# Will this change to a Trainium2 kernel pass its check?

The kernel runs 3 model parts in a row (fnetl, yuan, dsdec) on the 8 cores of one Trainium2 chip. It is written with Tile and Bass and kept as a source tree under src/, which a build step joins into one file. The check builds it, runs it in the instruction-level simulator with the race detector on, and compares the outputs with a reference. The source before the change passes.

## The change

~~~diff
--- a/src/common/plan.py
+++ b/src/common/plan.py
@@ -149,8 +149,8 @@
     "Y2T": ("W8", 0, (128, 8, 24, 2), bf),
     "SG3": ("W9", 0, (128, 6, 24), bf),
     "GT3": ("W2", 0, (128, 2, 6, 24), f32),
-    "FR0": ("F", 0, (128, 8, 192), bf),
-    "FR1": ("F", 3072, (128, 8, 192), bf),
+    "FR0": ("B", 0, (128, 8, 192), bf),
+    "FR1": ("B", 3072, (128, 8, 192), bf),
     "FS0": ("W9", 576, (128, 8, 24), bf),
     "FS1": ("W9", 960, (128, 8, 24), bf),
     "HID3": ("W9", 1344, (128, 6, 24), bf),
--- a/src/dsdec/stage_attend.py
+++ b/src/dsdec/stage_attend.py
@@ -32,21 +32,22 @@
     return kit.pe.tick(ins)
 def new_score(kit):
     nc, a, pe = kit.nc, kit.arena, kit.pe
-    for b in range(MINE):
-        for k in range(KC + 1):
+    for k in range(KC + 1):
+        for b in range(MINE):
             rows = 128 if k < KC else 64
             out = a.bank(2, 1)[32 * b : 32 * b + 32, :]
             ins = nc.tensor.matmul(out, a["QP"][:rows, k, b, :], a["LNT"][:rows, k, b : b + 1], start=k == 0, stop=k == KC)
     return pe.tick(ins)
-def softmax(kit, counts):
+def maximum(kit, i, count):
+    kit.pe.hold(kit.nc.vector, count)
+    bank = kit.arena.bank(i, 512 if i < 2 else 1, rows=ROWS)
+    kit.dve.tick(kit.nc.vector.tensor_reduce(kit.arena["STAT"][:ROWS, 16 + i : 17 + i], bank, AX.X, ALU.max))
+def softmax(kit):
     nc, a, pe, act, dve = kit.nc, kit.arena, kit.pe, kit.act, kit.dve
     stat = a["STAT"]
     top, total = stat[:ROWS, 16:19], stat[:ROWS, 24:27]
     low, whole, rate = (stat[:ROWS, 32 + j : 33 + j] for j in range(3))
     banks = [a.bank(0, 512, rows=ROWS), a.bank(1, 512, rows=ROWS), a.bank(2, 1, rows=ROWS)]
-    for i, bank in enumerate(banks):
-        pe.hold(nc.vector, counts[i])
-        dve.tick(nc.vector.tensor_reduce(top[:, i : i + 1], bank, AX.X, ALU.max))
     dve.chain()
     dve.hold(nc.scalar, dve.tick(nc.vector.tensor_reduce(low, top, AX.X, ALU.max, negate=True)))
     done = []
@@ -99,19 +100,26 @@
         made = new_token.key_column(kit, 7)
         for line, count in placed:
             line.hold(nc.tensor, count)
-        counts = [scores(kit, 0)]
+        s.ends(pe, a["GQ"])
+        counts = [scores(kit, half) for half in range(2)]
+        s.ends(pe, *a.get(*(f"{name}{b}" for name in ("LATT", "ROTT") for b in range(MINE))))
+        pe.hold(nc.gpsimd, counts[1])
+        kit.pool.chain()
+        for part in range(2):
+            kit.pool.tick(nc.gpsimd.memset(a[f"FR{part}"][:], 0.0))
+        s.ends(kit.pool, *a.get("FR0", "FR1"))
+        maximum(kit, 0, counts[0])
         turned = new_token.turned(kit, made, 7, 3)
-        counts.append(scores(kit, 1))
+        maximum(kit, 1, counts[1])
         dve.hold(nc.tensor, turned)
-        counts.append(new_score(kit))
-        done, fresh, rate = softmax(kit, counts)
+        maximum(kit, 2, new_score(kit))
+        done, fresh, rate = softmax(kit)
         pe.hold(nc.scalar, context(kit, done, fresh))
         dve.hold(nc.scalar)
         act.tick(nc.scalar.mul(a["CTX"][:ROWS, :], a.bank(6, 512, rows=ROWS), rate))
         s.ends(act, a["CTX"])
         s.last()
-        s.ends(pe, *a.get(*(f"{name}{b}" for name in ("LATT", "ROTT") for b in range(MINE))))
-        s.ends(pe, *a.get("QP", "GQ", "CB", "LNB", "M3", "KT", "LNT", "PR", "PD", "PRT", "LAT0", "LAT1", "LAT2"))
+        s.ends(pe, *a.get("QP", "CB", "LNB", "M3", "KT", "LNT", "PR", "PD", "PRT", "LAT0", "LAT1", "LAT2"))
         s.ends(act, *a.get("QP", "DR", "STAT", "EPS", "PR", "PRT"))
         s.ends(dve, *a.get("QP", "KT", "LNB", "GCR", "LNT", "STAT", "PR", "PD", "PRT", "CB"))
         s.ends_all(pe, act, dve)
--- a/src/dsdec/stage_out.py
+++ b/src/dsdec/stage_out.py
@@ -5,9 +5,6 @@
     nc, a, pe, act, dve = kit.nc, kit.arena, kit.pe, kit.act, kit.dve
     with kit.section("dsdec_out") as s:
         kit.stream.feed(until="WD3:0", after=(kit.pool, kit.pool.tick(nc.gpsimd.nop())))
-        nc.vector.memset(a["FR0"][:], 0.0)
-        dve.tick(nc.vector.memset(a["FR1"][:], 0.0))
-        s.ends(dve, *a.get("FR0", "FR1"))
         turned = a.bank(2, 2 * KC * B, dtype=mybir.dt.bfloat16).rearrange("p (h k t) -> p h k t", h=2, k=KC)
         for head in range(2):
             for k in range(KC):
--- a/src/fnetl/stage_ffn.py
+++ b/src/fnetl/stage_ffn.py
@@ -8,6 +8,7 @@
 ALL = 8 * HALF
 BIAS_BANK = 7
 EVEN_BANKS, AHEAD = (5, 6, 7, 0, 1, 2, 3, 4), 6
+FIRST_FOLDS = 4
 def residual(kit):
     nc, a, dve, pool = kit.nc, kit.arena, kit.dve, kit.pool
     both = a["STAT"][:, 0:KD]
@@ -101,11 +102,10 @@
 def even_down(kit):
     a, pe, act, dve = kit.arena, kit.pe, kit.act, kit.dve
     with kit.section("fnetl_even_down") as s:
-        folds = FoldHalves(kit, ("WQ", range(KD)))
-        folds.steps(2)
-        down(kit, s, EVEN, EVEN_BANKS, made=AHEAD, meanwhile=lambda m: folds.steps(2))
+        down(kit, s, EVEN, EVEN_BANKS, made=AHEAD)
         kit.stream.feed(until="LAT2", after=(pe, 1))
         s.ends_all(pe, act, dve)
+        FoldHalves(kit, ("WQ", range(FIRST_FOLDS, KD))).steps(KD)
         s.last()
         s.ends(pe, *a.get("H1", "WD1"))
         s.ends(act, *a.get("WQ", "FOLD", "YGA"))
--- a/src/fnetl/stage_norm.py
+++ b/src/fnetl/stage_norm.py
@@ -4,6 +4,7 @@
 from src.fnetl import stage_ffn
 from src.fnetl.config import EVEN, HALF, KD, ODD, ROWS, part_of
 from src.yuan import enter
+from src.yuan.prepare import FoldHalves
 HALVES = (slice(0, 4 * HALF), slice(4 * HALF, 8 * HALF))
 def summed(kit, s, part, place, banks):
     for h, bank in enumerate(banks):
@@ -17,11 +18,15 @@
         count, rate = norm.centered(kit, full, banks, sums, vec(kit, "fnetl_g_b0"), tokens=HALF, meanwhile=lambda: stage_ffn.even_down_ahead(kit, 0, 4))
         act.hold(nc.vector, count)
         dve.chain()
-        enter.run(kit, s, a["CV"][:, :, :HALF], rate, a.bank(4, HALF), lambda: stage_ffn.even_down_ahead(kit, 4, stage_ffn.AHEAD))
+        folds = FoldHalves(kit, ("WQ", range(stage_ffn.FIRST_FOLDS)))
+        def meanwhile():
+            stage_ffn.even_down_ahead(kit, 4, stage_ffn.AHEAD)
+            folds.steps(stage_ffn.FIRST_FOLDS)
+        enter.run(kit, s, a["CV"][:, :, :HALF], rate, a.bank(4, HALF), meanwhile)
         s.last()
         s.ends(pe, *a.get("CB", "IDF", "X1R", "VB", "SQ", "SQ2", "ONES_B", "H1", "WD1"))
-        s.ends(act, *a.get("VB", "VS", "CV", "SQ", "LNR", "Y0T", "EPS", "SQ2"))
-        s.ends(dve, *a.get("VB", "VS", "CV", "LNR", "Y0T", "VECB"))
+        s.ends(act, *a.get("VB", "VS", "CV", "SQ", "LNR", "Y0T", "EPS", "SQ2", "WQ", "FOLD", "YGA"))
+        s.ends(dve, *a.get("VB", "VS", "CV", "LNR", "Y0T", "VECB", "WQ", "FOLD", "YGA"))
         s.ends_all(pe, act, dve)
 def even(kit):
     nc, a, pe, act, dve = kit.nc, kit.arena, kit.pe, kit.act, kit.dve
--- a/src/schedule.py
+++ b/src/schedule.py
@@ -65,15 +65,16 @@
         exchange.start(sums[1])
         exchange.arrive()
         stage_norm.even(kit)
-        yuan_norm.first(kit)
+        yuan_norm.run(kit, 0)
         exchange.start(inputs[0])
         stage_norm.even_scaled(kit)
         stage_cache.turn(kit, 2, (4, 7, 5, 6))
-        stage_norm.rows(kit, 3)
-        yuan_norm.second(kit)
-        exchange.start(inputs[1], gather(a["LNR"][:, 80:120], a["RATE"][:]))
+        stage_norm.rows(kit, 0)
+        yuan_norm.run(kit, 1)
+        exchange.start(inputs[1])
         exchange.arrive(1)
-        yuan_ffn.first(kit)
+        yuan_ffn.first(kit, lambda s: yuan_norm.rates(kit, s))
+        exchange.start(gather(a["LNR"][:, 80:120], a["RATE"][:]))
         exchange.arrive()
     send(rows_to_root(kit, 0, a["Y0R"][:80, :], lambda rows: rows))
     store(kit, kit.nc.gpsimd, 0)
@@ -90,12 +91,13 @@
     stage_cache.turn(kit, 1, (1, 2, 3, 6, 7))
     stage_attend.run(kit)
     kit.tc.no_sync_barrier()
-    send(*(scatter_rows(a["CTX"][32 * b : 32 * b + 16, :], a["GC"][8 * b : 8 * b + 8]) for b in range(3)))
-    stage_out.run(kit)
+    contexts = [scatter_rows(a["CTX"][32 * b : 32 * b + 16, :], a["GC"][8 * b : 8 * b + 8]) for b in range(3)]
     rows = rows_to_root(kit, 1, a["Y1R"][:], lambda rows: rows.rearrange("t (h f) -> (t h) f", h=2))
     sums = [to_root(flat(a[f"FS{h}"]), a[f"FR{h}"][:], lambda r, h=h: a[f"FR{h}"][:, r, :], own=False) for h in range(2)]
     products = [gather(flat(a[f"OS{h}"]), a[f"GO{h}"][:]) for h in range(2)]
-    with kit.exchange.over(*a.get("GO0", "GO1"), rows.dst, *(part.dst for part in sums)):
+    with kit.exchange.over(*(part.dst for part in (*contexts, *products, rows, *sums))):
+        send(*contexts)
+        stage_out.run(kit)
         kit.exchange.start(*products)
         stage_finish.run(kit)
         send(rows)
--- a/src/yuan/enter.py
+++ b/src/yuan/enter.py
@@ -16,8 +16,9 @@
     s.at(dve.sem, sent, [a["ZR"]])
     dve.hold(nc.scalar, made)
     act.hold(nc.tensor, act.tick(nc.scalar.activation(squares, z, ACTF.Square)))
-    pe.hold(nc.scalar, pe.tick(norm.column_sum(kit, total, squares)))
+    summed = pe.tick(norm.column_sum(kit, total, squares))
     meanwhile()
+    pe.hold(nc.scalar, summed)
     norm.inverse_rms(kit, total, ROWS, 1024, place=a["LNZ"])
     s.ends(act, a["LNZ"])
 
--- a/src/yuan/stage_ffn.py
+++ b/src/yuan/stage_ffn.py
@@ -3,7 +3,7 @@
 from src.common.layout import cols
 from src.yuan.config import FT, KD, LATE, ROWS, T
 SILU, MULT = mybir.ActivationFunctionType.Silu, mybir.AluOpType.mult
-BANKS = ((0, 1), (2, 3), (4, 5), (6, 7))
+BANKS = ((4, 5), (6, 7), (0, 1), (2, 3))
 SHORT = FT[-1][1]
 def outputs(kit, m):
     count, up_from = FT[m][1], 64 if FT[m][1] <= 64 else 0
@@ -21,18 +21,23 @@
                     start=quarter == 0 and k == 0, stop=quarter == 3 and k == at + per - 1,
                 )
     return ins
-def first(kit):
+def first(kit, meanwhile):
     pe = kit.pe
     with kit.section("yuan_ffn_first") as s:
         for m in range(4):
+            if m == 2:
+                kit.act.hold(kit.nc.tensor)
             ins = products(kit, m, 0, 1)
             if m == 0:
                 pe.hold(kit.nc.sync, pe.tick(ins))
+                uses = meanwhile(s)
         pe.hold(kit.nc.gpsimd, pe.tick(ins))
         kit.pool.tick(kit.nc.gpsimd.nop())
         s.last()
         s.ends(pe, *kit.arena.get("IN0", "GATE0", "UP0"))
-        s.ends_all(pe)
+        for line, names in uses.items():
+            s.ends(line, *kit.arena.get(*names))
+        s.ends_all(*uses)
 def run(kit, aside):
     nc, a, pe, act, dve = kit.nc, kit.arena, kit.pe, kit.act, kit.dve
     with kit.section("yuan_ffn") as s:
@@ -83,7 +88,7 @@
             s.ends(dve, a[f"P24{part}"])
         dve.hold(nc.tensor, made[2])
         kit.stream.hold(nc.tensor, "WDN")
-        evacuate.by_receiver(kit, s, KD, (4, 5, 6, 7, 0, 1, 2, 3), product, per_part=8, tokens=ROWS, after_part=last_rows)
+        evacuate.by_receiver(kit, s, KD, (0, 1, 2, 3, 4, 5, 6, 7), product, per_part=8, tokens=ROWS, after_part=last_rows)
         s.last()
         s.ends(pe, *a.get("HID", "WDN"))
         s.ends(act, a["SG"])
--- a/src/yuan/stage_norm.py
+++ b/src/yuan/stage_norm.py
@@ -3,42 +3,30 @@
 from src.common.constants import LAST, vec
 from src.yuan.config import D, KZ, LATE, ROWS
 ACTF, ALU = mybir.ActivationFunctionType, mybir.AluOpType
-TOTAL = 2
-def half(kit, s, part):
+BANKS, TOTAL = (2, 3), 1
+def run(kit, part):
     nc, a, pe, act, dve = kit.nc, kit.arena, kit.pe, kit.act, kit.dve
-    fold.start(kit, part, a["ZR"][:])
-    full, m = fold.receive(kit, s, f"SUM{part}", part), slice(KZ * part, KZ * part + KZ)
-    bank = a.bank(part, 320).rearrange("p (m t) -> p m t", m=KZ)
-    pe.hold(nc.vector, full)
-    scaled = dve.tick(nc.vector.tensor_tensor(a[f"H2T{part}"][:], bank, norm.along(vec(kit, "yuan_g_m", KZ * part, KZ), ROWS), ALU.mult))
-    s.ends(dve, a[f"H2T{part}"])
-    dve.hold(nc.scalar, scaled)
-    squared = act.tick(nc.scalar.activation(a["SQ2"][:, m, :], bank, ACTF.Square))
-    act.hold(nc.vector, squared)
-    dve.tick(nc.vector.tensor_copy(a["X2"][:, m, :], bank))
-    act.hold(nc.tensor, squared)
-    return norm.column_sum(kit, a.bank(TOTAL, ROWS), a["SQ2"][:, m, :], first=part == 0, last=part == 1)
-def first(kit):
-    a, pe, act, dve = kit.arena, kit.pe, kit.act, kit.dve
-    with kit.section("yuan_norm_first") as s:
-        pe.tick(half(kit, s, 0))
+    with kit.section(f"yuan_norm{part}") as s:
+        fold.start(kit, BANKS[part], a["ZR"][:])
+        full, m = fold.receive(kit, s, f"SUM{part}", BANKS[part]), slice(KZ * part, KZ * part + KZ)
+        bank = a.bank(BANKS[part], 320).rearrange("p (m t) -> p m t", m=KZ)
+        pe.hold(nc.vector, full)
+        scaled = dve.tick(nc.vector.tensor_tensor(a[f"H2T{part}"][:], bank, norm.along(vec(kit, "yuan_g_m", KZ * part, KZ), ROWS), ALU.mult))
+        s.ends(dve, a[f"H2T{part}"])
+        dve.hold(nc.scalar, scaled)
+        act.hold(nc.vector, act.tick(nc.scalar.activation(a["SQ2"][:, m, :], bank, ACTF.Square)))
+        dve.tick(nc.vector.tensor_copy(a["X2"][:, m, :], bank))
         s.last()
-        s.ends(pe, *a.get("ZR", "SQ2", "ONES_B", "CB"))
+        s.ends(pe, *a.get("ZR", "CB"))
         s.ends(act, a["SQ2"])
         s.ends(dve, *a.get("X2", "VECB"))
         s.ends_all(pe, act, dve)
-def second(kit):
+def rates(kit, s):
     nc, a, pe, act, dve = kit.nc, kit.arena, kit.pe, kit.act, kit.dve
-    with kit.section("yuan_norm") as s:
-        pe.hold(nc.scalar, pe.tick(half(kit, s, 1)))
-        norm.inverse_rms(kit, a.bank(TOTAL, ROWS), ROWS, D)
-        s.ends(act, a["LNR"])
-        nc.scalar.preload_act_table(ACTF.Silu)
-        dve.chain()
-        dve.tick(nc.vector.tensor_scalar_mul(a["XM"][:], a["X2"][:, :, LATE:], a["MASKS"][:, LAST : LAST + 1]))
-        s.last()
-        s.ends(pe, *a.get("ZR", "SQ2", "ONES_B", "CB"))
-        s.ends(act, *a.get("SQ2", "EPS"))
-        s.ends(dve, *a.get("XM", "MASKS", "X2", "VECB"))
-        s.ends_all(pe, act, dve)
+    pe.hold(nc.scalar, pe.tick(norm.column_sum(kit, a.bank(TOTAL, ROWS), a["SQ2"][:])))
+    norm.inverse_rms(kit, a.bank(TOTAL, ROWS), ROWS, D)
+    s.ends(act, a["LNR"])
+    nc.scalar.preload_act_table(ACTF.Silu)
+    dve.tick(nc.vector.tensor_scalar_mul(a["XM"][:], a["X2"][:, :, LATE:], a["MASKS"][:, LAST : LAST + 1]))
+    return {pe: ("SQ2", "ONES_B"), act: ("EPS",), dve: ("XM", "MASKS", "X2")}
 
~~~

## Review

Nothing has been printed yet; the diff moves the yuan RMS work into a function that yuan_ffn.first runs between its products, and reorders BANKS. Which PSUM banks do products(kit, m, ...) write for each m, and what does each section of src/yuan/stage_ffn.py hold and end on before the change?

~~~text
$ cat -n src/yuan/stage_ffn.py | sed -n '1,75p'
1	from concourse import mybir
2	from src.common import evacuate, norm
3	from src.common.layout import cols
4	from src.yuan.config import FT, KD, LATE, ROWS, T
5	SILU, MULT = mybir.ActivationFunctionType.Silu, mybir.AluOpType.mult
6	BANKS = ((0, 1), (2, 3), (4, 5), (6, 7))
7	SHORT = FT[-1][1]
8	def outputs(kit, m):
9	    count, up_from = FT[m][1], 64 if FT[m][1] <= 64 else 0
10	    gate, up = (kit.arena.bank(bank, T) for bank in BANKS[m % 4])
11	    return gate[:count, :], up[up_from : up_from + count, :]
12	def products(kit, m, *quarters):
13	    a, (first, count), per = kit.arena, FT[m], KD // 4
14	    for quarter in quarters:
15	        half, at = quarter // 2, per * (quarter % 2)
16	        got = a[f"IN{half}"][:].rearrange("p r (k t) -> p r k t", k=KD // 2)
17	        for k in range(at, at + per):
18	            for out, name in zip(outputs(kit, m), ("GATE", "UP")):
19	                ins = kit.nc.tensor.matmul(
20	                    out, a[f"{name}{half}"][:, k, first : first + count], got[:, :, k, :],
21	                    start=quarter == 0 and k == 0, stop=quarter == 3 and k == at + per - 1,
22	                )
23	    return ins
24	def first(kit):
25	    pe = kit.pe
26	    with kit.section("yuan_ffn_first") as s:
27	        for m in range(4):
28	            ins = products(kit, m, 0, 1)
29	            if m == 0:
30	                pe.hold(kit.nc.sync, pe.tick(ins))
31	        pe.hold(kit.nc.gpsimd, pe.tick(ins))
32	        kit.pool.tick(kit.nc.gpsimd.nop())
33	        s.last()
34	        s.ends(pe, *kit.arena.get("IN0", "GATE0", "UP0"))
35	        s.ends_all(pe)
36	def run(kit, aside):
37	    nc, a, pe, act, dve = kit.nc, kit.arena, kit.pe, kit.act, kit.dve
38	    with kit.section("yuan_ffn") as s:
39	        made = []
40	        kit.stream.aside(nc.scalar, aside, 0)
41	        kit.stream.feed(until="GCR")
42	        kit.stream.hold(nc.tensor, "GATE1:0", "UP1:0")
43	        for m in range(4):
44	            products(kit, m, 2)
45	        kit.stream.hold(nc.tensor, "GATE1:1", "UP1:1")
46	        for m, (_, count) in enumerate(FT):
47	            if m >= 4:
48	                dve.hold(nc.tensor, made[m - 4])
49	                products(kit, m, 0, 1, 2)
50	            full = pe.tick(products(kit, m, 3))
51	            (gate, up), scaled, gated = outputs(kit, m), a["GT"][:count, m % 2], a["SG"][:count, m % 2, :]
52	            pe.hold(nc.vector, full)
53	            rate = a["RATE"][:count].rearrange("p r t -> p (r t)")
54	            over = dve.tick(nc.vector.tensor_tensor(scaled[:, 0, :], gate, rate, MULT))
55	            dve.tick(nc.vector.tensor_tensor(scaled[:, 1, :], up, rate, MULT))
56	            dve.hold(nc.scalar, over)
57	            act.hold(nc.vector, act.tick(nc.scalar.activation(gated, scaled[:, 0, :], SILU)))
58	            dve.chain()
59	            if m == len(FT) - 1:
60	                nc.vector.tensor_tensor(a["HID"][64 : 64 + count, m, :], gated, scaled[:, 1, :], MULT)
61	            made.append(dve.tick(nc.vector.tensor_tensor(a["HID"][:count, m, :], gated, scaled[:, 1, :], MULT)))
62	        s.ends(act, a["GT"])
63	        s.ends(dve, *a.get("GT", "RATE"))
64	        s.ends(pe, *a.get("IN0", "IN1", "GATE0", "UP0", "GATE1", "UP1"))
65	        nc.scalar.preload_act_table_set(norm.TABLES)
66	        def product(blocks, outs):
67	            for m, out in zip(blocks, outs):
68	                for k in range(len(FT) - 1):
69	                    if m == 0:
70	                        dve.hold(nc.tensor, made[k])
71	                    nc.tensor.matmul(out, a["WDN"][:, k, cols(m)], a["HID"][:, k, :], start=k == 0, stop=False)
72	            if blocks[0] == 0:
73	                dve.hold(nc.tensor, made[-1])
74	            return [
75	                nc.tensor.matmul(out, a["WDN"][half, len(FT) - 1, cols(m)], a["HID"][half, len(FT) - 1, :], start=False, stop=True)
~~~

The lines show outputs taking bank pairs from BANKS[m % 4]: with the new BANKS, m=2 writes banks 0 and 1, so it meets TOTAL = 1 of the moved column sum, and m=3 writes banks 2 and 3, which yuan_norm run reads. The diff calls norm.inverse_rms: which engine reads the total bank there, and does that read tick act?

~~~text
$ cat -n src/common/norm.py | sed -n '1,60p'
1	from concourse import mybir
2	ACTF, ALU = mybir.ActivationFunctionType, mybir.AluOpType
3	TABLES = "natural_log_exp_and_others"
4	def over(ap, blocks):
5	    return ap.unsqueeze(1).to_broadcast([ap.shape[0], blocks, ap.shape[1]])
6	def along(ap, tokens):
7	    return ap.unsqueeze(2).to_broadcast([ap.shape[0], ap.shape[1], tokens])
8	def column_sum(kit, total, src, *, first=True, last=True):
9	    blocks = src.shape[1]
10	    for m in range(blocks):
11	        ins = kit.nc.tensor.matmul(total, kit.arena["ONES_B"][:], src[:, m, :], start=first and m == 0, stop=last and m == blocks - 1)
12	    return ins
13	def inverse_rms(kit, total, tokens, width, rows=128, place=None):
14	    nc, act, lnr = kit.nc, kit.act, place or kit.arena["LNR"]
15	    second = lnr.shape[1] // 2
16	    log, rate = lnr[:rows, :tokens], lnr[:rows, second : second + tokens]
17	    act.tick(nc.scalar.activation(log, total, ACTF.Ln, bias=kit.arena["EPS"][:rows], scale=1.0 / width))
18	    act.chain()
19	    return act.tick(nc.scalar.activation(rate, log, ACTF.Exp, scale=-0.5)), rate
20	def centered(kit, full, banks, sums, gain, *, tokens, width=1024, places=("VB", "VS", "CV", "SQ"), rates=None, meanwhile=None):
21	    nc, a, pe, act, dve = kit.nc, kit.arena, kit.pe, kit.act, kit.dve
22	    vb, vs, cv, sq = a.get(*places)
23	    half = lambda t, h: t[:, 4 * h : 4 * h + 4, :tokens]
24	    def out(line, copy, to, h):
25	        step = 4 // len(banks[h])
26	        for i, bank in enumerate(banks[h]):
27	            at = 4 * h + step * i
28	            ins = copy(to[:, at : at + step, :tokens], bank.rearrange("p (m t) -> p m t", m=step))
29	        return line.tick(ins)
30	    pe.hold(nc.scalar, full[0])
31	    low = out(act, nc.scalar.copy, vb, 0)
32	    moved = out(act, nc.scalar.copy, vs, 0)
33	    pe.hold(nc.vector, full[1])
34	    high = out(dve, nc.vector.tensor_copy, vb, 1)
35	    out(dve, nc.vector.tensor_copy, vs, 1)
36	    act.hold(nc.tensor, low)
37	    column_sum(kit, sums[0], half(vb, 0), last=False)
38	    dve.hold(nc.tensor, high)
39	    pe.hold(nc.vector, pe.tick(column_sum(kit, sums[0], half(vb, 1), first=False)))
40	    act.hold(nc.vector, moved)
41	    dve.chain()
42	    for h in range(2):
43	        minus = nc.vector.scalar_tensor_tensor(half(cv, h), over(sums[0], 4), -1.0 / width, half(vs, h), ALU.mult, ALU.add)
44	        dve.hold(nc.scalar, dve.tick(minus))
45	        act.hold(nc.tensor, act.tick(nc.scalar.activation(half(sq, h), half(cv, h), ACTF.Square)))
46	        ins = column_sum(kit, sums[1], half(sq, h), first=h == 0, last=h == 1)
47	    pe.hold(nc.scalar, pe.tick(ins))
48	    if meanwhile:
49	        meanwhile()
50	    for h in range(2):
51	        act.hold(nc.vector, act.n - 1 + h)
52	        dve.tick(nc.vector.tensor_tensor(half(cv, h), half(cv, h), along(gain[:, 4 * h : 4 * h + 4], tokens), ALU.mult))
53	    return inverse_rms(kit, sums[1], tokens, width, place=rates)
~~~

inverse_rms in src/common/norm.py lines 17-19 reads total in a ticked scalar activation and then ticks the Exp behind chain, so a later act.hold on the tensor engine would cover both. The diff also reorders src/schedule.py: what runs between yuan_norm part 0, part 1, exchange.start and yuan_ffn.first, and what is live across exchange.over there?

~~~text
$ cat -n src/schedule.py | sed -n '1,80p'
1	from src.common.exchange import gather, scatter, scatter_rows, scatter_tokens, to_partner, to_root
2	from src.common.kit import Kit
3	from src.dsdec import config as dsdec_config
4	from src.dsdec import loads as dsdec_loads
5	from src.dsdec import stage_attend, stage_cache, stage_out, stage_queries
6	from src.dsdec import stage_ffn as dsdec_ffn
7	from src.dsdec import stage_finish as dsdec_finish
8	from src.fnetl import config as fnetl_config
9	from src.fnetl import loads as fnetl_loads
10	from src.fnetl import stage_ffn, stage_norm, stage_rows
11	from src.yuan import config as yuan_config
12	from src.yuan import loads as yuan_loads
13	from src.yuan import prepare, stage_attention, stage_finish
14	from src.yuan import stage_ffn as yuan_ffn
15	from src.yuan import stage_norm as yuan_norm
16	def spec():
17	    return {**fnetl_config.SPEC, **yuan_config.SPEC, **dsdec_config.SPEC}
18	def flat(t):
19	    return t[:].rearrange("p m t -> p (m t)")
20	def run(tc, ins, outs):
21	    kit = Kit(tc, ins, outs)
22	    kit.stream.plan(
23	        fnetl_loads.plan(kit), yuan_loads.plan(kit), yuan_loads.gate_up(kit, 0)[2:], dsdec_loads.sequence(kit, 2),
24	        yuan_loads.gate_up(kit, 1), yuan_loads.down(kit), dsdec_loads.first(kit), dsdec_loads.rest(kit),
25	    )
26	    fnetl(kit)
27	    yuan(kit)
28	    dsdec(kit)
29	    assert not kit.stream.pending, kit.stream.pending[0].key
30	def halves(kit, name):
31	    return (gather(flat(kit.arena[f"{name}{part}"]), kit.arena[f"IN{part}"][:]) for part in range(2))
32	def scatter_parts(kit):
33	    return (scatter(kit.arena[f"OUT{part}"][:], kit.arena[f"SUM{part}"][:]) for part in range(2))
34	def rows_to_root(kit, i, src, each):
35	    rows = kit.rows[i][:, :]
36	    return to_root(src, rows, lambda r: each(rows[r * rows.shape[0] // 8 : (r + 1) * rows.shape[0] // 8, :]))
37	def store(kit, engine, i):
38	    for _ in kit.exchange.on_root([engine.engine]):
39	        engine.dma_start(kit.outs[i][:, :], kit.rows[i][:, :])
40	def fnetl(kit):
41	    a, exchange = kit.arena, kit.exchange
42	    stage_rows.partial(kit)
43	    exchange.send(to_partner(lambda rank: a["PS"][:, 1 - rank % 2], a["PX"][:]))
44	    stage_rows.run(kit)
45	    with exchange.over(*a.get("IN0", "IN1")):
46	        odd, even = halves(kit, "X1B")
47	        exchange.send(odd)
48	        stage_ffn.odd(kit)
49	        exchange.send(even)
50	    with exchange.over(*a.get("SUM0", "GZ", "RATEZ", "SUME")):
51	        exchange.send(scatter(a["OUT0"][:], a["SUM0"][:]))
52	        stage_ffn.even_up(kit)
53	        prepare.turn_angles(kit, (2, 3))
54	        stage_norm.run(kit)
55	        exchange.send(gather(flat(a["ZR"]), a["GZ"][:]), gather(a["LNZ"][:, 40:80], a["RATEZ"][:]))
56	        stage_ffn.even_down(kit)
57	        exchange.send(scatter(a["OUT1"][:], a["SUME"][:]))
58	def yuan(kit):
59	    a, exchange, send = kit.arena, kit.exchange, kit.exchange.send
60	    with exchange.over(*a.get("SUM0", "SUM1", "IN0", "IN1", "RATE")):
61	        sums, inputs = [list(parts) for parts in (scatter_parts(kit), halves(kit, "H2T"))]
62	        stage_attention.run(kit)
63	        exchange.start(sums[0])
64	        exchange.arrive(block=True)
65	        exchange.start(sums[1])
66	        exchange.arrive()
67	        stage_norm.even(kit)
68	        yuan_norm.first(kit)
69	        exchange.start(inputs[0])
70	        stage_norm.even_scaled(kit)
71	        stage_cache.turn(kit, 2, (4, 7, 5, 6))
72	        stage_norm.rows(kit, 3)
73	        yuan_norm.second(kit)
74	        exchange.start(inputs[1], gather(a["LNR"][:, 80:120], a["RATE"][:]))
75	        exchange.arrive(1)
76	        yuan_ffn.first(kit)
77	        exchange.arrive()
78	    send(rows_to_root(kit, 0, a["Y0R"][:80, :], lambda rows: rows))
79	    store(kit, kit.nc.gpsimd, 0)
80	    yuan_ffn.run(kit, dsdec_loads.keys(kit))
~~~

That same look leaves open how a section orders itself, because the diff uses s.ends, s.last, s.ends_all, hold, tick, chain and bank without defining them. In which files and lines are section, ends, ends_all, last, hold, tick, chain, arrive, over and start defined in src?

~~~text
$ grep -rnE 'def (section|ends|ends_all|last|hold|tick|chain|arrive|over|start|at|bank|get|__getitem__|feed|receive|steps|send|even_down_ahead|down|scores|turned|context|key_column|rows)\b|class ' src
src/common/norm.py:4:def over(ap, blocks):
src/common/section.py:1:class Section:
src/common/section.py:13:    def ends(self, line, *tensors):
src/common/section.py:15:    def ends_all(self, *lines):
src/common/section.py:18:    def at(self, sem, value, tensors):
src/common/section.py:20:    def last(self):
src/common/kit.py:6:class Kit:
src/common/kit.py:19:    def section(self, name):
src/common/arena.py:5:class Arena:
src/common/arena.py:18:    def __getitem__(self, name):
src/common/arena.py:28:    def get(self, *names):
src/common/arena.py:30:    def bank(self, i, cols, *, rows=128, at=0, dtype=mybir.dt.float32):
src/common/lines.py:1:class Line:
src/common/lines.py:6:    def tick(self, instruction):
src/common/lines.py:10:    def hold(self, engine, count=None):
src/common/lines.py:12:    def chain(self):
src/common/stream.py:7:class Stream:
src/common/stream.py:22:    def feed(self, size=None, *, until=None, after=None):
src/common/stream.py:37:    def start(self, load):
src/common/stream.py:54:    def hold(self, engine, *keys):
src/common/fold.py:4:def start(kit, bank, residual):
src/common/fold.py:7:def receive(kit, s, place, bank, *, first=False, cols=slice(0, 320), last=True):
src/common/exchange.py:7:class Part(NamedTuple):
src/common/exchange.py:28:class Exchange:
src/common/exchange.py:32:    def over(self, *outs, rooted=False):
src/common/exchange.py:39:    def send(self, *parts):
src/common/exchange.py:49:    def start(self, *parts):
src/common/exchange.py:55:    def arrive(self, count=None, *, block=False):
src/build.py:43:class Module:
src/build.py:112:            self.edit(n.lineno, line.index(n.name.encode(), line.index(b"class " if isinstance(n, ast.ClassDef) else b"def ", n.col_offset) + 4), n.name, self.prefix + n.name)
src/fnetl/stage_ffn.py:59:def down(kit, s, part, banks, filled=None, made=0, meanwhile=None):
src/fnetl/stage_ffn.py:97:def even_down_ahead(kit, first, last):
src/fnetl/stage_norm.py:43:def rows(kit, bank):
src/dsdec/stage_ffn.py:57:        def down(part, ks):
src/dsdec/stage_attend.py:24:def scores(kit, half):
src/dsdec/stage_attend.py:63:def context(kit, done, fresh):
src/dsdec/stage_queries.py:8:class Queries:
src/dsdec/new_token.py:26:def key_column(kit, bank):
src/dsdec/new_token.py:32:def turned(kit, made, turned_bank, key_bank):
src/yuan/project.py:8:class Projection:
(44 lines in all)
~~~

The old schedule lines 60-77 run yuan_norm around stage_norm calls and start IN1 and RATE together before arrive(1); the grep puts over, start and arrive at lines 32-55 of src/common/exchange.py. What does arrive count, does over forbid a send inside it, and would contexts and products share a semaphore once dsdec opens over first?

~~~text
$ cat -n src/common/exchange.py | sed -n '1,80p'
1	from contextlib import contextmanager
2	from typing import NamedTuple
3	from concourse import bass, mybir
4	from concourse.libnrt import PhysicalAddress, get_dma_mask_from_physical, logical_to_physical_core_id
5	CORES = [list(range(8))]
6	ARMS = 128
7	class Part(NamedTuple):
8	    src: object
9	    dst: object
10	    form: dict
11	    slot: object = None
12	    own: bool = True
13	    pair: bool = False
14	    def direct(self):
15	        return self.pair or self.slot is not None
16	def gather(src, dst):
17	    return Part(src, dst, dict(repeat="R p f -> S p R f"))
18	def scatter(src, dst):
19	    return Part(src, dst, dict(rearrange="R p S f -> S p R f"))
20	def scatter_tokens(src, dst):
21	    return Part(src, dst, dict(rearrange="R (S b) c -> S (b R) c"))
22	def scatter_rows(src, dst):
23	    return Part(src, dst, dict(rearrange="R (S h) c -> S R h c"))
24	def to_root(src, dst, slot, own=True):
25	    return Part(src, dst, {}, slot, own)
26	def to_partner(src, dst):
27	    return Part(src, dst, {}, pair=True)
28	class Exchange:
29	    def __init__(self, tc):
30	        self.tc, self.opened, self.sems, self.under_way = tc, None, [], []
31	    @contextmanager
32	    def over(self, *outs, rooted=False):
33	        outs = [out if isinstance(out, bass.AP) else out[:] for out in outs]
34	        with self.tc.collective(replica_groups=CORES, shared_outs=outs, sems=len(outs), alternate_barrier_sems=rooted) as cc:
35	            self.opened, self.sems = cc, list(cc.sems)
36	            yield
37	            assert not self.sems and not self.under_way, f"{len(self.sems)} sends are missing"
38	            self.opened = None
39	    def send(self, *parts):
40	        direct = [part for part in parts if part.direct()]
41	        if not self.opened:
42	            with self.over(*(part.dst for part in parts), rooted=len(direct) == len(parts)):
43	                return self.send(*parts)
44	        self.start(*(part for part in parts if not part.direct()))
45	        self.arrive(block=bool(direct))
46	        if direct:
47	            self._point_to_point([(part, self.sems.pop(0)) for part in direct])
48	        self.tc.no_sync_barrier()
49	    def start(self, *parts):
50	        for part in parts:
51	            arrived = self.sems.pop(0)
52	            step = self.opened.remote_dma_broadcast_einops(part.dst, part.src, remote_sem=arrived, **part.form)
53	            self.under_way.append((part.dst, arrived, step))
54	        self.tc.no_sync_barrier()
55	    def arrive(self, count=None, *, block=False):
56	        now, self.under_way = self.under_way[:count], self.under_way[count:] if count else []
57	        for dst, arrived, step in now:
58	            self.opened.wait_inc(arrived, step, acquire=[dst], block_collective=block)
59	    def _point_to_point(self, parts):
60	        cc = self.opened
61	        for arm in self.tc.SwitchCoreId([mybir.EngineType.Pool], n=ARMS):
62	            rank = rank_of(arm)
63	            for part, arrived in parts:
64	                to = core_of(arm, rank ^ 1 if part.pair else 0)
65	                if part.pair or rank or part.own:
66	                    src, dst = (part.src(rank), part.dst) if part.pair else (part.src, part.slot(rank))
67	                    engines = get_dma_mask_from_physical(int(arm), to.phys)
68	                    cc.remote_dma(dst, src, remote_sem=arrived, pid=to.pnc, routing_id=to.rid, dma_engine_mask=engines)
69	            for part, arrived in parts:
70	                senders = [rank ^ 1] if part.pair else [] if rank else range(0 if part.own else 1, 8)
71	                if senders:
72	                    masks = [get_dma_mask_from_physical(core_of(arm, r).phys, int(arm)) for r in senders]
73	                    cc.wait_inc(arrived, sum(mask.bit_count() for mask in masks), acquire=[part.dst])
74	    def on_root(self, engines):
75	        for arm in self.tc.SwitchCoreId(engines, n=ARMS):
76	            if rank_of(arm) == 0:
77	                yield arm
78	def rank_of(arm):
79	    return arm.logical % 8
80	def core_of(arm, rank):
~~~

exchange.py lines 49-58 show that arrive(1) takes the first started part and that each part pops its own semaphore, so contexts and products stay apart when over lists contexts first. The diff moves FR0 and FR1 to region B at 0 and 3072: which tiles of src lie in regions B and F, at what offsets and shapes?

~~~text
$ grep -rnE '\("(B|F)", |^    "?(B|F)"?: |"(LATT|ROTT|GQ|CTX|GC|LNR|RATE|SQ2|X2|XM|H2T0|H2T1|IN0|GATE0|UP0|SUM0|SUM1|YGA|FOLD|WQ|ZR)": ' src/common/plan.py
6:    "B": 32768,
9:    "F": 27648,
29:    "YGA": ("K", 2272, (128, 16), f32),
36:    "LNR": ("K", 4320, (128, 160), f32),
58:    "FOLD": ("H", 0, (128, 4, 256), bf),
71:    "SUM0": ("H", 2048, (128, 8, 320), bf),
72:    "SUM1": ("H", 7168, (128, 8, 320), bf),
75:    "IN0": ("IN", 0, (128, 8, 320), bf),
77:    "GATE0": ("A", 0, (128, 8, 688), bf),
78:    "UP0": ("A", 11008, (128, 8, 688), bf),
81:    "WQ": ("B", 0, (128, 16, 256), bf),
82:    "WK": ("B", 8192, (128, 16, 256), bf),
83:    "WV": ("B", 16384, (128, 16, 256), bf),
84:    "WO": ("B", 24576, (128, 2, 2048), bf),
86:    "ZR": ("W12", 0, (128, 8, 40), bf),
99:    "X2": ("W1", 0, (128, 16, 40), f32),
101:    "RATE": ("W7", 0, (128, 8, 40), f32),
102:    "SQ2": ("W2", 2560, (128, 16, 40), bf),
103:    "H2T0": ("W2", 3840, (128, 8, 40), bf),
104:    "H2T1": ("W2", 4480, (128, 8, 40), bf),
109:    "XM": ("W11", 0, (128, 16, 24), bf),
114:    "LATT0": ("B", 0, (128, 4, 1024), bf),
115:    "LATT1": ("B", 8192, (128, 4, 1024), bf),
116:    "LATT2": ("B", 16384, (128, 4, 1024), bf),
117:    "ROTT0": ("B", 24576, (128, 1024), bf),
118:    "ROTT1": ("B", 26624, (128, 1024), bf),
119:    "ROTT2": ("B", 28672, (128, 1024), bf),
122:    "LAT0": ("F", 0, (128, 8, 512), bf),
123:    "LAT1": ("F", 8192, (128, 8, 512), bf),
124:    "LAT2": ("F", 16384, (128, 8, 512), bf),
125:    "ROT0": ("F", 24576, (128, 8, 64), bf),
126:    "ROT1": ("F", 25600, (128, 8, 64), bf),
127:    "ROT2": ("F", 26624, (128, 8, 64), bf),
130:    "WUKT": ("B", 30720, (128, 2, 512), bf),
146:    "CTX": ("W6", 3808, (128, 512), bf),
152:    "FR0": ("F", 0, (128, 8, 192), bf),
153:    "FR1": ("F", 3072, (128, 8, 192), bf),
160:    "GQ": ("OUT", 2464, (24, 1224), bf),
162:    "GC": ("OUT", 6144, (24, 2, 512), bf),
~~~

plan.py puts FR0 and FR1 (3072 bytes a partition each) into bytes 0 to 6143 of B, inside LATT0 at B 0, LATT and ROTT fill B up to byte 30719 and WUKT the rest; GQ sits at OUT 2464. Hazards: the gpsimd memset against LATT0 readers, and the earlier ends of GQ. Which engine reads LATT and GQ last in stage_attend.py?

~~~text
$ cat -n src/dsdec/stage_attend.py | sed -n '1,80p'
1	from concourse import mybir
2	from src.common.constants import BLOCKS
3	from src.dsdec import new_token
4	from src.dsdec.config import B, HEAD_ROW, KC, MINE, TILES
5	ACTF, ALU, AX, BF = mybir.ActivationFunctionType, mybir.AluOpType, mybir.AxisListType, mybir.dt.bfloat16
6	ROWS = 96
7	def place_queries(kit, banks):
8	    nc, a, pe, act, dve = kit.nc, kit.arena, kit.pe, kit.act, kit.dve
9	    out = []
10	    for head in range(2):
11	        turned = a.bank(banks[head], (KC + 1) * B, dtype=BF).rearrange("p (k t) -> p k t", t=B)
12	        for k in range(KC + 1):
13	            rows = 128 if k < KC else 64
14	            first = HEAD_ROW * head + 128 * k
15	            ins = nc.tensor.transpose(turned[:rows, k, :], a["GQ"][:, first : first + rows], a["CB"][:B, :B])
16	        line, engine = (act, nc.scalar) if head else (dve, nc.vector)
17	        copy = nc.scalar.copy if head else nc.vector.tensor_copy
18	        pe.hold(engine, pe.tick(ins))
19	        place = a["QP"][:, :, :, 0:16].rearrange("p k b (r h) -> p k b r h", h=2)[:, :, :, :, head]
20	        copy(place[:, 0:KC], turned[:, 0:KC, :].rearrange("p k (b r) -> p k b r", b=MINE))
21	        last = copy(place[:64, KC], turned[:64, KC, :].rearrange("p (b r) -> p b r", b=MINE))
22	        out.append((line, line.tick(last)))
23	    return out
24	def scores(kit, half):
25	    nc, a = kit.nc, kit.arena
26	    cols = slice(512 * half, 512 * half + 512)
27	    for k in range(KC + 1):
28	        for b in range(MINE):
29	            q, keys = (a["QP"][:, k, b, :], a[f"LATT{b}"][:, k, cols]) if k < KC else (a["QP"][:64, k, b, :], a[f"ROTT{b}"][:64, cols])
30	            out = a.bank(half, 512)[32 * b : 32 * b + 32, :]
31	            ins = nc.tensor.matmul(out, q, keys, start=k == 0, stop=k == KC)
32	    return kit.pe.tick(ins)
33	def new_score(kit):
34	    nc, a, pe = kit.nc, kit.arena, kit.pe
35	    for b in range(MINE):
36	        for k in range(KC + 1):
37	            rows = 128 if k < KC else 64
38	            out = a.bank(2, 1)[32 * b : 32 * b + 32, :]
39	            ins = nc.tensor.matmul(out, a["QP"][:rows, k, b, :], a["LNT"][:rows, k, b : b + 1], start=k == 0, stop=k == KC)
40	    return pe.tick(ins)
41	def softmax(kit, counts):
42	    nc, a, pe, act, dve = kit.nc, kit.arena, kit.pe, kit.act, kit.dve
43	    stat = a["STAT"]
44	    top, total = stat[:ROWS, 16:19], stat[:ROWS, 24:27]
45	    low, whole, rate = (stat[:ROWS, 32 + j : 33 + j] for j in range(3))
46	    banks = [a.bank(0, 512, rows=ROWS), a.bank(1, 512, rows=ROWS), a.bank(2, 1, rows=ROWS)]
47	    for i, bank in enumerate(banks):
48	        pe.hold(nc.vector, counts[i])
49	        dve.tick(nc.vector.tensor_reduce(top[:, i : i + 1], bank, AX.X, ALU.max))
50	    dve.chain()
51	    dve.hold(nc.scalar, dve.tick(nc.vector.tensor_reduce(low, top, AX.X, ALU.max, negate=True)))
52	    done = []
53	    for i, bank in enumerate(banks):
54	        cols = slice(512 * i, 512 * i + 512) if i < 2 else slice(1024, 1025)
55	        ins = nc.scalar.activation(a["PR"][:ROWS, cols], bank, ACTF.Exp, bias=low, accum_out=total[:, i : i + 1])
56	        done.append(act.tick(ins))
57	    act.hold(nc.vector, done[2])
58	    dve.tick(nc.vector.tensor_reduce(whole, total, AX.X, ALU.add))
59	    dve.chain()
60	    dve.tick(nc.vector.reciprocal(rate, whole))
61	    fresh = dve.tick(nc.vector.tensor_scalar_mul(a["PD"][:ROWS, :], a["CB"][:ROWS, BLOCKS : BLOCKS + 3], a["PR"][:ROWS, 1024:1025]))
62	    return done, fresh, rate
63	def context(kit, done, fresh):
64	    nc, a, pe, act, dve = kit.nc, kit.arena, kit.pe, kit.act, kit.dve
65	    ident, prt = a["CB"], a["PRT"]
66	    moved = []
67	    for half in range(2):
68	        act.hold(nc.tensor, done[half])
69	        turned = a.bank(3 + half, 4 * ROWS, dtype=BF)
70	        for t in range(4):
71	            at = 128 * (4 * half + t)
72	            ins = nc.tensor.transpose(turned[:, ROWS * t : ROWS * t + ROWS], a["PR"][:ROWS, at : at + 128], ident[:ROWS, :ROWS])
73	        line, engine = (act, nc.scalar) if half else (dve, nc.vector)
74	        copy = nc.scalar.copy if half else nc.vector.tensor_copy
75	        pe.hold(engine, pe.tick(ins))
76	        moved.append((line, line.tick(copy(prt[:, 4 * half : 4 * half + 4, :].rearrange("p t r -> p (t r)"), turned))))
77	    dve.hold(nc.tensor, fresh)
78	    last = a.bank(5, ROWS, rows=MINE, dtype=BF)
79	    pe.hold(nc.vector, pe.tick(nc.tensor.transpose(last, a["PD"][:ROWS, :], ident[:ROWS, :ROWS])))
80	    moved.append((dve, dve.tick(nc.vector.tensor_copy(prt[:MINE, TILES, :], last))))
~~~

Lines 15 and 29 show PE reading GQ in place_queries and LATT, ROTT in scores; context reads PR and PRT, and what follows line 80 is unseen. Whether the pool memset may follow on counts[1] alone depends on sections. What do ends, ends_all, last and the section's closing guarantee in src/common/section.py, and which semaphores does it register?

~~~text
$ cat -n src/common/section.py | sed -n '1,60p'
1	class Section:
2	    def __init__(self, kit, name):
3	        self.kit, self.done = kit, {}
4	        self.guard = kit.tc.tile_critical(name=name, done=self.done)
5	    def __enter__(self):
6	        for line in self.kit.lines:
7	            line.n = 0
8	        self.kit.arena.touched.clear()
9	        self.kit.arena.used.clear()
10	        self.kit.stream.enter(self)
11	        self.guard.__enter__()
12	        return self
13	    def ends(self, line, *tensors):
14	        self.at(line.sem, line.n, tensors)
15	    def ends_all(self, *lines):
16	        for line in lines:
17	            self.ends(line, *(self.kit.arena.banks[i] for i in sorted(self.kit.arena.touched)))
18	    def at(self, sem, value, tensors):
19	        self.done.setdefault((sem, value), []).extend(t[:] for t in tensors)
20	    def last(self):
21	        for line in self.kit.lines:
22	            if line.n:
23	                line.chain()
24	                line.tick(line.engine.nop())
25	                self.at(line.sem, line.n, ())
26	    def __exit__(self, *exc):
27	        self.kit.stream.close()
28	        listed = {t.name for tensors in self.done.values() for t in tensors}
29	        missing = {name for name in self.kit.arena.used if self.kit.arena.placed[name].name not in listed}
30	        assert exc[0] or not missing, f"done= leaves out {sorted(missing)}: the section would drain"
31	        for line in self.kit.lines:
32	            assert exc[0] or not line.n or (line.sem, line.n) in self.done, "last() is missing"
33	        return self.guard.__exit__(*exc)
~~~

section.py lines 6-7 and 20-25 show that counts restart at 0 per section and that last chains and ticks a nop for each used line. New hazard from the diff: SQ2 of part 0 must now survive the stage_norm and stage_cache sections until rates sums it. Who names SQ2 in src, and what shares regions W2, H (FOLD) and OUT (GC, GQ)?

~~~text
$ grep -rnE '"SQ2"|^    "\w+": \("(W2|H|OUT)",|"GO[01]":|class FoldHalves' src
src/common/plan.py:58:    "FOLD": ("H", 0, (128, 4, 256), bf),
src/common/plan.py:60:    "CV": ("W2", 0, (128, 8, 80), f32),
src/common/plan.py:61:    "SQ": ("W2", 2560, (128, 8, 80), bf),
src/common/plan.py:62:    "X1B0": ("W2", 3840, (128, 8, 40), bf),
src/common/plan.py:63:    "X1B1": ("W2", 4480, (128, 8, 40), bf),
src/common/plan.py:71:    "SUM0": ("H", 2048, (128, 8, 320), bf),
src/common/plan.py:72:    "SUM1": ("H", 7168, (128, 8, 320), bf),
src/common/plan.py:73:    "OUT0": ("OUT", 0, (128, 8, 320), bf),
src/common/plan.py:74:    "OUT1": ("OUT", 5120, (128, 8, 320), bf),
src/common/plan.py:100:    "GT": ("W2", 0, (128, 2, 2, 320), bf),
src/common/plan.py:102:    "SQ2": ("W2", 2560, (128, 16, 40), bf),
src/common/plan.py:103:    "H2T0": ("W2", 3840, (128, 8, 40), bf),
src/common/plan.py:104:    "H2T1": ("W2", 4480, (128, 8, 40), bf),
src/common/plan.py:128:    "WUK": ("H", 0, (128, 4, 256), bf),
src/common/plan.py:129:    "WUV": ("H", 2048, (128, 4, 256), bf),
src/common/plan.py:131:    "WO3": ("H", 4096, (128, 2, 2048), bf),
src/common/plan.py:132:    "GX0": ("W2", 0, (128, 8, 192), bf),
src/common/plan.py:133:    "GX1": ("W2", 3072, (128, 8, 192), bf),
src/common/plan.py:135:    "GO0": ("OUT", 0, (128, 8, 192), bf),
src/common/plan.py:136:    "GO1": ("OUT", 3072, (128, 8, 192), bf),
src/common/plan.py:141:    "DR": ("W2", 0, (128, 576), f32),
src/common/plan.py:142:    "SQ3": ("W2", 2560, (128, 16, 24), bf),
src/common/plan.py:143:    "H3T": ("W2", 3840, (128, 16, 24), bf),
src/common/plan.py:151:    "GT3": ("W2", 0, (128, 2, 6, 24), f32),
src/common/plan.py:159:    "QS": ("OUT", 0, (24, 1224), bf),
src/common/plan.py:160:    "GQ": ("OUT", 2464, (24, 1224), bf),
src/common/plan.py:162:    "GC": ("OUT", 6144, (24, 2, 512), bf),
src/fnetl/stage_norm.py:22:        s.ends(pe, *a.get("CB", "IDF", "X1R", "VB", "SQ", "SQ2", "ONES_B", "H1", "WD1"))
src/fnetl/stage_norm.py:23:        s.ends(act, *a.get("VB", "VS", "CV", "SQ", "LNR", "Y0T", "EPS", "SQ2"))
src/yuan/enter.py:14:    squares, z = a["SQ2"][:, 0:KZ, :], part_of(a["Y0T"][:], ODD)
src/yuan/prepare.py:5:class FoldHalves:
src/yuan/stage_norm.py:16:    squared = act.tick(nc.scalar.activation(a["SQ2"][:, m, :], bank, ACTF.Square))
src/yuan/stage_norm.py:20:    return norm.column_sum(kit, a.bank(TOTAL, ROWS), a["SQ2"][:, m, :], first=part == 0, last=part == 1)
src/yuan/stage_norm.py:26:        s.ends(pe, *a.get("ZR", "SQ2", "ONES_B", "CB"))
src/yuan/stage_norm.py:27:        s.ends(act, a["SQ2"])
src/yuan/stage_norm.py:40:        s.ends(pe, *a.get("ZR", "SQ2", "ONES_B", "CB"))
src/yuan/stage_norm.py:41:        s.ends(act, *a.get("SQ2", "EPS"))
~~~

The grep gives SQ at W2 2560, 8*80*2 = 1280 bytes, the same bytes as SQ2 (16*40*2 = 1280), so a write to the first 640 bytes of SQ between yuan_norm0 and rates would overwrite part 0 of SQ2. GO0 and GO1 fill OUT 0 to 6143, below GC. Which tiles do even, even_scaled and rows in src/fnetl/stage_norm.py touch?

~~~text
$ cat -n src/fnetl/stage_norm.py | sed -n '1,75p'
1	from concourse import mybir
2	from src.common import fold, norm
3	from src.common.constants import vec
4	from src.fnetl import stage_ffn
5	from src.fnetl.config import EVEN, HALF, KD, ODD, ROWS, part_of
6	from src.yuan import enter
7	HALVES = (slice(0, 4 * HALF), slice(4 * HALF, 8 * HALF))
8	def summed(kit, s, part, place, banks):
9	    for h, bank in enumerate(banks):
10	        fold.start(kit, bank, kit.arena["X1R"][:, part, 4 * h : 4 * h + 4, :].rearrange("p m t -> p (m t)"))
11	    return [fold.receive(kit, s, place, bank, cols=HALVES[h], last=h == 1) for h, bank in enumerate(banks)]
12	def run(kit):
13	    nc, a, pe, act, dve = kit.nc, kit.arena, kit.pe, kit.act, kit.dve
14	    with kit.section("fnetl_norm") as s:
15	        full = summed(kit, s, ODD, "SUM0", (0, 1))
16	        banks, sums = [[a.bank(bank, 4 * HALF)] for bank in (0, 1)], [a.bank(bank, HALF) for bank in (2, 3)]
17	        count, rate = norm.centered(kit, full, banks, sums, vec(kit, "fnetl_g_b0"), tokens=HALF, meanwhile=lambda: stage_ffn.even_down_ahead(kit, 0, 4))
18	        act.hold(nc.vector, count)
19	        dve.chain()
20	        enter.run(kit, s, a["CV"][:, :, :HALF], rate, a.bank(4, HALF), lambda: stage_ffn.even_down_ahead(kit, 4, stage_ffn.AHEAD))
21	        s.last()
22	        s.ends(pe, *a.get("CB", "IDF", "X1R", "VB", "SQ", "SQ2", "ONES_B", "H1", "WD1"))
23	        s.ends(act, *a.get("VB", "VS", "CV", "SQ", "LNR", "Y0T", "EPS", "SQ2"))
24	        s.ends(dve, *a.get("VB", "VS", "CV", "LNR", "Y0T", "VECB"))
25	        s.ends_all(pe, act, dve)
26	def even(kit):
27	    nc, a, pe, act, dve = kit.nc, kit.arena, kit.pe, kit.act, kit.dve
28	    with kit.section("fnetl_norm_even") as s:
29	        full = summed(kit, s, EVEN, "SUME", (4, 5))
30	        banks, sums = [[a.bank(bank, 4 * HALF)] for bank in (4, 5)], [a.bank(bank, HALF) for bank in (6, 7)]
31	        norm.centered(kit, full, banks, sums, vec(kit, "fnetl_g_b0"), tokens=HALF, places=("VBE", "VSE", "CVE", "SQE"), rates=a["LNZ"])
32	        s.last()
33	        s.ends(pe, *a.get("CB", "IDF", "X1R", "VBE", "SQE", "ONES_B"))
34	        s.ends(act, *a.get("VBE", "VSE", "CVE", "SQE", "LNZ", "EPS"))
35	        s.ends(dve, *a.get("VBE", "VSE", "CVE", "VECB"))
36	        s.ends_all(pe, act, dve)
37	def even_scaled(kit):
38	    a, dve = kit.arena, kit.dve
39	    with kit.section("fnetl_even_scaled") as s:
40	        enter.scaled(kit, a["CVE"][:], a["LNZ"][:, HALF : 2 * HALF], part_of(a["Y0T"][:], EVEN))
41	        s.last()
42	        s.ends(dve, *a.get("CVE", "LNZ", "Y0T", "VECB"))
43	def rows(kit, bank):
44	    nc, a, pe, act = kit.nc, kit.arena, kit.pe, kit.act
45	    with kit.section("fnetl_y0") as s:
46	        turned = a.bank(bank, 1024, rows=ROWS, dtype=mybir.dt.bfloat16)
47	        for m in range(KD):
48	            ins = nc.tensor.transpose(turned[:, 128 * m : 128 * m + 128], a["Y0T"][:, m, :], a["CB"][:, :128])
49	        pe.hold(nc.scalar, pe.tick(ins))
50	        act.tick(nc.scalar.copy(a["Y0R"][:ROWS, :], turned))
51	        s.ends(act, a["Y0R"])
52	        s.last()
53	        s.ends(pe, *a.get("CB", "Y0T"))
54	        s.ends_all(pe, act)
~~~

even_scaled touches CVE, LNZ, Y0T and VECB, and rows touches Y0T, CB, Y0R and one bank, so neither touches SQ; stage_cache.turn is unread. The grep put FoldHalves at src/yuan/prepare.py line 5, and the diff runs it in two sections with split ranges. What state, load holds and FOLD slots does each object use, and which waits guard slot reuse?

~~~text
$ cat -n src/yuan/prepare.py | sed -n '1,70p'
1	from concourse import mybir
2	from src.yuan.config import KZ
3	ALU = mybir.AluOpType
4	RING = 4
5	class FoldHalves:
6	    def __init__(self, kit, *pieces):
7	        self.kit, self.todo, self.added = kit, [(place, k) for place, blocks in pieces for k in blocks], []
8	    def steps(self, count):
9	        kit, nc = self.kit, self.kit.nc
10	        for _ in range(min(count, len(self.todo))):
11	            (place, k), n = self.todo.pop(0), len(self.added)
12	            w, high = kit.arena[place], kit.arena["FOLD"][:, n % RING, :]
13	            if k == 0 or n == 0:
14	                kit.stream.hold(nc.scalar, place)
15	            if n >= RING:
16	                kit.dve.hold(nc.scalar, self.added[n - RING])
17	            low, high_gain = (kit.arena["YGA"][:, at : at + 1] for at in (k, k + KZ))
18	            kit.act.hold(nc.vector, kit.act.tick(nc.scalar.mul(high, w[:, k + KZ, :], high_gain)))
19	            self.added.append(kit.dve.tick(nc.vector.scalar_tensor_tensor(w[:, k, :], w[:, k, :], low, high, ALU.mult, ALU.add)))
20	def turn_angles(kit, banks):
21	    nc, a, pe, dve = kit.nc, kit.arena, kit.pe, kit.dve
22	    with kit.section("yuan_angles") as s:
23	        turned = []
24	        for c, bank in enumerate(banks):
25	            out = a.bank(bank, 320)
26	            for i in range(4):
27	                for half in (slice(0, 64), slice(64, 128)):
28	                    ins = nc.tensor.matmul(out[half, 80 * i : 80 * i + 80], a["CSN"][:, c, i, :], a["CB"][:80, :80], start=True, stop=True)
29	            turned.append((out, pe.tick(ins)))
30	        for (out, count), place in zip(turned, a.get("COS2", "SIN2")):
31	            pe.hold(nc.vector, count)
32	            dve.tick(nc.vector.tensor_copy(place[:], out))
33	        s.last()
34	        s.ends(pe, *a.get("CSN", "CB"))
35	        s.ends(dve, *a.get("COS2", "SIN2"))
36	        s.ends_all(pe, dve)
~~~

prepare.py lines 13-19 show FoldHalves holding the load on scalar at its first step, guarding ring slots by dve counts within one section, with no PSUM. Two questions remain from lines already printed: does Arena's getitem let FR0 replace LATT0 inside one section, and does Stream.hold allow WQ to be held again in a second section?

~~~text
$ grep -rnE 'self\.(placed|tc|live|regions|spaces|used|touched|loads|started|pending|sem|n|held|waits|inside|section|lanes|queues|fresh|known)\b|def (hold|chain|tick|__getitem__|start|enter|close)|wait|release|overlap|for key|keys' src/common
src/common/kit.py:8:        self.tc, self.nc, self.ins, self.outs = tc, tc.nc, ins, outs
src/common/arena.py:7:        self.nc, self.placed = nc, {}
src/common/arena.py:15:        self.touched = set()
src/common/arena.py:16:        self.used = set()
src/common/arena.py:18:    def __getitem__(self, name):
src/common/arena.py:19:        self.used.add(name)
src/common/arena.py:20:        if name not in self.placed:
src/common/arena.py:26:            self.placed[name] = self.nc.alloc_sbuf_tensor_at(name, list(shape), dtype, offset=self.start[region] + offset)
src/common/arena.py:27:        return self.placed[name]
src/common/arena.py:31:        self.touched.add(i)
src/common/lines.py:4:        self.sem = tc.alloc_semaphore(f"line_{name}")
src/common/lines.py:5:        self.n = 0
src/common/lines.py:6:    def tick(self, instruction):
src/common/lines.py:7:        instruction.then_inc(self.sem, 1)
src/common/lines.py:8:        self.n += 1
src/common/lines.py:9:        return self.n
src/common/lines.py:10:    def hold(self, engine, count=None):
src/common/lines.py:11:        engine.wait_ge(self.sem, self.n if count is None else count)
src/common/lines.py:12:    def chain(self):
src/common/lines.py:13:        self.engine.wait_ge(self.sem, self.n)
src/common/stream.py:13:        self.section = None
src/common/stream.py:15:        self.pending, self.tickets = [], {}
src/common/stream.py:17:    def enter(self, section):
src/common/stream.py:18:        self.section, self.counts = section, [0] * RING
src/common/stream.py:21:            self.pending += loads
src/common/stream.py:26:            size = sum(map(kilobytes, self.pending[: 1 + max(i for i, x in enumerate(self.pending) if x.key == until)]))
src/common/stream.py:27:        while self.pending and size >= kilobytes(self.pending[0]) - 0.01:
src/common/stream.py:28:            load = self.pending.pop(0)
src/common/stream.py:35:            self.section.at(self.sides[lane], 16 * len(loads), (load.target,))
src/common/stream.py:36:            self.tickets[load.key] = [Ticket(self.section, self.sides[lane], 16 * len(loads))]
src/common/stream.py:37:    def start(self, load):
src/common/stream.py:43:            engine.wait_ge(self.sems[i], self.counts[i])
src/common/stream.py:47:    def close(self):
src/common/stream.py:50:            self.section.at(self.sems[i], self.counts[i], {id(load.target): load.target for load in self.group}.values())
src/common/stream.py:51:            self.tickets.setdefault(self.group[0].key, []).append(Ticket(self.section, self.sems[i], self.counts[i]))
src/common/stream.py:54:    def hold(self, engine, *keys):
src/common/stream.py:56:        for ticket in (t for key in keys for t in self.tickets[key]):
src/common/stream.py:57:            if ticket.section is self.section:
src/common/stream.py:58:                engine.wait_ge(ticket.sem, ticket.value)
src/common/constants.py:37:def start_vectors(kit, engine):
(52 lines in all)
~~~

arena.py line 26 allocates each name at a fixed offset, so FR0 does not displace LATT0 by itself, and stream.py lines 56-58 wait only on tickets of the current section, so a second hold of WQ is allowed. The check now runs: does the changed kernel pass, given that stage_cache.turn, evacuate.by_receiver and stage_attend from line 81 were not read?

## Verdict

1. The change moves the yuan rate into yuan_ffn_first, the FR memsets onto gpsimd, four folds into fnetl_norm, and opens dsdec's exchange earlier.
2. Heaviest: TOTAL is bank 1, and m=2 writes banks 0 and 1. Before, TOTAL was bank 2, summed over the sections yuan_norm_first and yuan_norm. Now norm.py lines 17-19 tick Ln and Exp, and act.hold on tensor stands before m=2, so the reads finish first. m=0 and m=1 use banks 4 to 7. Closed.
3. SQ2 part 0 must now survive until rates. SQ has the same bytes (W2 2560), but even_scaled and rows (lines 37-54) touch neither. stage_cache.turn was not read: open, likely harmless.
4. FR0 and FR1 lie in LATT0's bytes (B 0 to 6143). scores (line 29) reads LATT; the memset holds on counts[1], after both halves. Later LATT readers in unseen lines: likely none.
5. GO0 and GO1 overlap GQ, whose PE transposes precede its new ends. GC starts at OUT 6144, behind GO1. Semaphores pop in the listed order (exchange.py line 51). Closed, except for the unread order in stage_finish.
6. Folds: ring waits stay inside one object (prepare.py lines 15-16), FOLD ends before SUM0 (H 2048), and stream.py line 57 permits the second hold. That WQ is fed before fnetl_norm is likely, but open.
7. by_receiver's bank order changes along with BANKS; group sizes were not read, so it stays open, likely safe. Result: passes.

Forecast: passes.

## The check

~~~text
tile_stack_fnetl_yuan_dsdec.py: 39 modules, 2094 lines
Relative error of output 0 in the simulator: 3.311e-03
Relative error of output 1 in the simulator: 6.543e-03
Relative error of output 2 in the simulator: 7.509e-03
1 passed
~~~

## What the pass rests on

The check passed with relative errors 3.311e-03, 6.543e-03 and 7.509e-03, so the answer passes held; stage_cache.turn, by_receiver and lines from 81 of stage_attend stay unread. The diff gave PE the act hold ahead of m=2. With that hold gone, does the race detector report the Ln read of bank 1 against the matmuls of m=2?

The act.hold on tensor ahead of m=2 in yuan_ffn.first orders two accesses to PSUM bank 1: the Ln activation in inverse_rms reads the column sum there (TOTAL = 1), and the m=2 matmuls write the up output into the same bank. pe.hold on scalar orders the column sum before Ln, but nothing else in the lines read makes PE wait for act after it. Without the hold the overwrite is unordered with the read, so the race detector should report a data race between the Activation read and the PE write in that section.

~~~diff
--- a/src/yuan/stage_ffn.py
+++ b/src/yuan/stage_ffn.py
@@ -25,8 +25,6 @@
     pe = kit.pe
     with kit.section("yuan_ffn_first") as s:
         for m in range(4):
-            if m == 2:
-                kit.act.hold(kit.nc.tensor)
             ins = products(kit, m, 0, 1)
             if m == 0:
                 pe.hold(kit.nc.sync, pe.tick(ins))
~~~

Data race: the detector raises RaceCondition on PSUM bank 1 between the scalar engine's Ln read in inverse_rms (src/common/norm.py line 17) and the m=2 matmul of products in src/yuan/stage_ffn.py. The build likely goes through.

~~~text
tile_stack_fnetl_yuan_dsdec.py: 39 modules, 2092 lines
E   concourse.bass_interp.WorkerRaceCondition: Worker process crashed during simulation: 1 (exit code 1), 2 (exit code 1), 3 (exit code 1), 4 (exit code 1), 5 (exit code 1), 6 (exit code 1), 7 (exit code 1), 8 (exit code 1)
E   Worker 1 raised bass_rust.PsumBankConflict: PSUM bank conflict (core 0): PE WRITE(bank1) and the earlier Activation READ(bank1) both use PSUM bank 1, partitions 0-31, and nothing orders them: the earlier instruction is Activation instruction #113 and engine PE is only synchronized with Activation instructions through #112. Two engines may not access one 2048-byte PSUM bank within the same 32-partition quadrant at the same time, reads included and whether or not their bytes overlap (here partitions 0-127 on Activation and 0-127 on PE): the bank is one single-ported RAM per partition and the hardware does not arbitrate. On trn2 the NEFF runs to completion and NRT reports TRAINIUM_NC_ERROR_TYPE_PSUM_COLLISION (NRT_EXEC_COMPLETED_WITH_ERR, code 1004), a colliding read can return corrupted data and a colliding Activation or DVE write is mostly dropped; measured for every pairing of a PE write, an Activation read or write and a DVE read or write in one block, clean across quadrants and across banks. Order the two with a semaphore wait, or put them on different banks. (neuron-cc's sched
E   Prior Instruction I-1857 : ACT Activation wait:S[line_act]>=107 out=[dt.float32@timed_kernel/LNR_679_set:[[160, 128], [1, 40]]] in=[dt.float32@bank1_set:[[512, 128], [1, 40]], dt.float32@timed_kernel/EPS_160_set:[[1, 128], [1, 1]], 0.00048828125, 0] func=ActivationFunctionType.Ln  update:S[line_act]++1 layer=timed_kernel
E   Current Instruction I-1880 :  PE Matmult out=[dt.float32@bank1_set:[[512, 128], [1, 320]]] in=[dt.bfloat16@timed_kernel/IN0_706_set:[[2560, 128], [320, 8], [1, 40]], dt.bfloat16@timed_kernel/UP0_106_set+256:[[5504, 128], [1, 128]]] start_tensor_calc=True stop_tensor_calc=False tile_size=(128, 128) tile_position=(0, 0)  layer=timed_kernel
E   Prior READ AP: PhysicalAccessPattern(ap=[[512, 128], [1, 40]], offset=0, dtype=dt.float32, dynamic_ap_info=None, memref='bank1', memsetref='bank1_set', shape_register=None, bass_ap=None)
E   Current WRITE AP: PhysicalAccessPattern(ap=[[512, 128], [1, 320]], offset=0, dtype=dt.float32, dynamic_ap_info=None, memref='bank1', memsetref='bank1_set', shape_register=None, bass_ap=None)
E   Prior Instruction Traceback:
E     File "test_sim_stack_fnetl_yuan_dsdec.py", line 1161, in test_tile_stack_fnetl_yuan_dsdec
E       _rtest()
E     File "test_sim_stack_fnetl_yuan_dsdec.py", line 867, in test_tile_stack_fnetl_yuan_dsdec
E       _ret = tile_stack_fnetl_yuan_dsdec_kernel(tc, ins, outs)
E     File "src/main.py:5, in tile_stack_fnetl_yuan_dsdec_kernel
E       schedule__run(tc, ins, outs)
E     File "src/schedule.py:27, in schedule__run
E       schedule__yuan(kit)
E     File "src/schedule.py:76, in schedule__yuan
E       yuan_stage_ffn__first(kit, lambda s: yuan_stage_norm__rates(kit, s))
E     File "src/yuan/stage_ffn.py:31, in yuan_stage_ffn__first
E       uses = meanwhile(s)
E     File "src/schedule.py:76, in <lambda>
E       yuan_stage_ffn__first(kit, lambda s: yuan_stage_norm__rates(kit, s))
E     File "src/yuan/stage_norm.py:27, in yuan_stage_norm__rates
E       common_norm__inverse_rms(kit, a.bank(yuan_stage_norm__TOTAL, yuan_config__ROWS), yuan_config__ROWS, yuan_config__D)
E     File "src/common/norm.py:17, in common_norm__inverse_rms
E       act.tick(nc.scalar.activation(log, total, common_norm__ACTF.Ln, bias=kit.arena["EPS"][:rows], scale=1.0 / width))
E   Current Instruction Traceback:
E     File "test_sim_stack_fnetl_yuan_dsdec.py", line 1161, in test_tile_stack_fnetl_yuan_dsdec
E       _rtest()
E     File "test_sim_stack_fnetl_yuan_dsdec.py", line 867, in test_tile_stack_fnetl_yuan_dsdec
E       _ret = tile_stack_fnetl_yuan_dsdec_kernel(tc, ins, outs)
E     File "src/main.py:5, in tile_stack_fnetl_yuan_dsdec_kernel
E       schedule__run(tc, ins, outs)
E     File "src/schedule.py:27, in schedule__run
E       schedule__yuan(kit)
E     File "src/schedule.py:76, in schedule__yuan
E       yuan_stage_ffn__first(kit, lambda s: yuan_stage_norm__rates(kit, s))
E     File "src/yuan/stage_ffn.py:28, in yuan_stage_ffn__first
E       ins = yuan_stage_ffn__products(kit, m, 0, 1)
E     File "src/yuan/stage_ffn.py:19, in yuan_stage_ffn__products
E       ins = kit.nc.tensor.matmul(
E   (The other workers' errors are in this exception's `raised`, and on stderr.)
1 failed
~~~

## Why

In the changed first of src/yuan/stage_ffn.py, PE puts the column sum into PSUM bank 1 (TOTAL), Ln of inverse_rms reads it there, and the m=2 products write their up output into bank 1. The act.hold on the tensor engine before m=2 makes PE wait on line_act until Ln and Exp have ticked. With only that hold removed, the check failed: nothing ordered PE's write to bank 1 after the Ln read. The runs do not isolate the SQ2, FR0/FR1, fold or exchange changes.

The try's forecast named the error RaceCondition; the name printed for worker 1 is PsumBankConflict, on the forecast pair of accesses.

In these runs, PE products into the PSUM bank of an earlier Ln read held while ordered behind that read, and failed when that order was removed.

Read before the verdict: src/yuan/stage_ffn.py:1-75, src/common/norm.py:1-60, src/schedule.py:1-80, src/common/exchange.py:1-80, src/dsdec/stage_attend.py:1-80, src/common/section.py:1-60, src/fnetl/stage_norm.py:1-75, src/yuan/prepare.py:1-70.
